# Will this change to a Trainium2 kernel pass its check?

The kernel runs 3 model parts in a row (gemma270, modernb, openelm) on the 8 cores of one Trainium2 chip. It is written with Tile and Bass and kept as a source tree under src/, which a build step joins into one file. The check builds it, runs it in the instruction-level simulator with the race detector on, and compares the outputs with a reference. The source before the change passes.

## The change

~~~diff
--- a/src/common/exchange.py
+++ b/src/common/exchange.py
@@ -1,8 +1,8 @@
 from contextlib import contextmanager
 from src.common.hw import ALL_CORES
 @contextmanager
-def opened(core, outs, sems):
-    with core.tc.collective(replica_groups=ALL_CORES, shared_outs=[o[:] for o in outs], sems=sems) as cc:
+def opened(core, outs, sems, stream=None):
+    with core.tc.collective(replica_groups=ALL_CORES, shared_outs=[o[:] for o in outs], sems=sems, stream=stream) as cc:
         yield cc
 def gather(core, cc, slot, sends, whole):
     total = 0
--- a/src/common/order.py
+++ b/src/common/order.py
@@ -6,6 +6,9 @@
     info = mybir.DependencyInfo(mybir.DependencyClass.NoSync, mybir.DependencyReason.DATA)
     for e in earlier:
         core.tc.add_manual_dep(ins_of(later), ins_of(e).name, info, reason="order set by hand")
+def as_written(core, *engines):
+    names = {"PE": mybir.EngineType.PE, "DVE": mybir.EngineType.DVE, "ACT": mybir.EngineType.Activation, "Pool": mybir.EngineType.Pool, "SP": mybir.EngineType.SP}
+    return core.tc.manual_schedule(engines={names[e] for e in engines})
 @contextmanager
 def behind(core, *earlier):
     with ExitStack() as stack:
--- a/src/common/rope.py
+++ b/src/common/rope.py
@@ -1,10 +1,10 @@
-from src.common.hw import ALU, F32, P
-def pair_tables(core, c, s, cos, sin, lo, hi, scale=1.0):
-    v = core.nc.gpsimd
-    v.tensor_scalar(c[:, 0, :], cos, lo, scale, ALU.mult, ALU.mult)
-    v.tensor_scalar(c[:, 1, :], cos, hi, scale, ALU.mult, ALU.mult)
-    v.tensor_scalar(s[:, 0, :], sin, hi, -scale, ALU.mult, ALU.mult)
-    v.tensor_scalar(s[:, 1, :], sin, lo, scale, ALU.mult, ALU.mult)
+from src.common.hw import ACT, ALU, F32, P
+def pair_tables(core, c, s, cos, sin, lo, hi, on_act=False):
+    for out, x, gain in ((c[:, 0, :], cos, lo), (s[:, 0, :], sin, hi), (c[:, 1, :], cos, hi), (s[:, 1, :], sin, lo)):
+        if on_act:
+            core.nc.scalar.activation(out, x, ACT.Copy, scale=gain)
+        else:
+            core.nc.gpsimd.tensor_scalar(out, x, gain, 1.0, ALU.mult, ALU.mult)
 def turn_key(core, out, x, c, s, r, n):
     v = core.nc.vector
     a = core.tmp("work_a", [P, 2, n], F32)
@@ -12,7 +12,8 @@
     v.tensor_tensor(a[:], x, c, ALU.mult)
     for e in range(2):
         v.tensor_tensor(b[:, e, :], x[:, 1 - e, :], s[:, e, :], ALU.mult)
-    v.tensor_tensor(a[:], a[:], b[:], ALU.add)
+    for e, op in enumerate((ALU.subtract, ALU.add)):
+        v.tensor_tensor(a[:, e, :], a[:, e, :], b[:, e, :], op)
     v.tensor_tensor(out[:], a[:], r[:].unsqueeze(1).to_broadcast([P, 2, n]), ALU.mult)
 def turn_queries(core, rows, x, c, s, heads, n):
     v = core.nc.vector
@@ -22,8 +23,8 @@
     v.tensor_tensor(a[:], x, c.unsqueeze(1).to_broadcast([P, heads, 2, n]), ALU.mult)
     for e in range(2):
         v.tensor_tensor(b[:, :, e, :], x[:, :, 1 - e, :], s[:, e, :].unsqueeze(1).to_broadcast(shape), ALU.mult)
-    for e in range(2):
+    for e, op in enumerate((ALU.subtract, ALU.add)):
         split = lambda t: t[:, :, e, :].rearrange("p h (b q) -> p h b q", q=32)
-        done = v.tensor_tensor(rows(e), split(a), split(b), ALU.add)
+        done = v.tensor_tensor(rows(e), split(a), split(b), op)
     return done
 
--- a/src/common/stream.py
+++ b/src/common/stream.py
@@ -1,4 +1,4 @@
-from concourse import mybir
+from src.common.order import as_written
 RING = 6
 class Stream:
     def __init__(self, core):
@@ -22,7 +22,7 @@
         self.into(t, source if isinstance(source, list) else [((slice(0, parts),), source)])
         self.tiles[name] = t
     def run(self, loads):
-        with self.core.tc.manual_schedule(engines={mybir.EngineType.SP}):
+        with as_written(self.core, "SP"):
             for x in loads:
                 self.into(*x) if len(x) == 2 else self.load(*x)
     def hold(self, *tiles):
--- a/src/gemma270/ffn.py
+++ b/src/gemma270/ffn.py
@@ -2,29 +2,34 @@
 from src.common.matmul import cols, project
 from src.gemma270.config import DIM_TILES, HIDDEN_BANKS, HIDDEN_TILES
 from src.gemma270.project import output_bank
-def ffn(core, i, g):
-    nc, s, w, n = core.nc, f"g{i}.", core.stream, g.size
-    h, hid = core.tile(s + "h2" + g.tag), core.tile(s + "hid" + g.tag)
-    acc, sums = output_bank(core, g)
-    def down(f):
+class Ffn:
+    def __init__(self, core, i, g):
+        self.core, self.i, self.g = core, i, g
+        self.acc, self.sums = output_bank(core, g)
+        self.last = None
+    def down(self, f):
+        core, s, n = self.core, f"g{self.i}.", self.g.size
+        hid, w = core.tile(s + "hid" + self.g.tag), core.stream[f"{s}w_down{f // 4}"]
         for o in range(DIM_TILES):
             start, stop = f == 0 and o == 0, f == HIDDEN_TILES - 1
-            done = nc.tensor.matmul(acc[:, o, :], w[f"{s}w_down{f // 4}"][:, f % 4, cols(o)], hid[:, f, :], start=start, stop=stop, skip_group_check=True)
-        return done
-    step = g.hidden_step
-    for j, first in enumerate(range(0, HIDDEN_TILES, step)):
-        ps = core.arena.bank(HIDDEN_BANKS[j % 2], [step * 2 * n])[:, 0 : step * 2 * n].rearrange("p (f j n) -> p f j n", f=step, j=2)
-        for f in range(step):
-            c, at = (first + f) // 4, cols((first + f) % 4)
-            project(core, ps[:, f, 0, :], w[f"{s}w_gate{c}"], at, h, DIM_TILES)
-            project(core, ps[:, f, 1, :], w[f"{s}w_up{c}"], at, h, DIM_TILES)
-        a = core.tmp("act", [P, step, n], BF16, 2)
-        core.act(a[:], ps[:, :, 0, :], ACT.Gelu_apprx_tanh)
-        nc.vector.tensor_tensor(hid[:, first : first + step, :], a[:], ps[:, :, 1, :], ALU.mult)
-        for f in range(first - step, first):
-            if f >= 0:
-                down(f)
-    for f in range(HIDDEN_TILES - step, HIDDEN_TILES):
-        done = down(f)
-    return acc, sums, done
+            self.last = core.nc.tensor.matmul(self.acc[:, o, :], w[:, f % 4, cols(o)], hid[:, f, :], start=start, stop=stop, skip_group_check=True)
+    def run(self, first, last):
+        core, s, n, step = self.core, f"g{self.i}.", self.g.size, self.g.hidden_step
+        h, hid = core.tile(s + "h2" + self.g.tag), core.tile(s + "hid" + self.g.tag)
+        for t in range(first, last, step):
+            ps = core.arena.bank(HIDDEN_BANKS[t // step % 2], [step * 2 * n])[:, 0 : step * 2 * n].rearrange("p (f j n) -> p f j n", f=step, j=2)
+            for f in range(step):
+                c, at = (t + f) // 4, cols((t + f) % 4)
+                project(core, ps[:, f, 0, :], core.stream[f"{s}w_gate{c}"], at, h, DIM_TILES)
+                project(core, ps[:, f, 1, :], core.stream[f"{s}w_up{c}"], at, h, DIM_TILES)
+            a = core.tmp("act", [P, step, n], BF16, 2)
+            core.act(a[:], ps[:, :, 0, :], ACT.Gelu_apprx_tanh)
+            core.nc.vector.tensor_tensor(hid[:, t : t + step, :], a[:], ps[:, :, 1, :], ALU.mult)
+            for f in range(t - step, t):
+                if f >= 0:
+                    self.down(f)
+        if last == HIDDEN_TILES:
+            for f in range(HIDDEN_TILES - step, HIDDEN_TILES):
+                self.down(f)
+        return self
 
--- a/src/gemma270/plan.py
+++ b/src/gemma270/plan.py
@@ -1,7 +1,7 @@
 from src.common.arena import Buf
 from src.common.hw import BF16, F32, I32
 from src.common.stream import rows_of
-from src.gemma270.config import DIM_TILES, GROUPS, HIDDEN_TILES, LAYERS, TOKENS
+from src.gemma270.config import A, DIM_TILES, GROUPS, HIDDEN_TILES, LAYERS, TOKENS
 STAGES = ["g0.preA", "g0.preB", "g0.attA", "g0.outA", "g0.ffnA", "g0.attB", "g0.postA", "g1.preA", "g0.outB", "g0.ffnB"]
 STAGES += ["g1.attA", "g1.outA", "g1.preB", "g1.ffnA", "g1.attB", "g1.postA", "g1.outB", "g1.ffnB", "g1.postB"]
 def buffers():
@@ -23,6 +23,7 @@
             b.append(Buf(f"g{i}.{kind}", [2, n], F32, f"g{i}.preA" if i == 0 else "g0.ffnA", f"g{i}.preB"))
         for g in GROUPS:
             s, t, m = f"g{i}.", g.tag, g.size
+            end = "attB" if g is A else "ffnB"
             b += [
                 Buf(s + "h" + t, [DIM_TILES, m], BF16, s + "pre" + t, s + "pre" + t),
                 Buf(s + "k" + t, [2, m], BF16, s + "pre" + t, s + "att" + t),
@@ -33,8 +34,8 @@
                 Buf(s + "keys" + t, [8, 2, m], BF16, s + "pre" + t, s + "attB"),
                 Buf(s + "vals" + t, [g.key_tiles, 256], BF16, s + "pre" + t, s + "attB"),
                 Buf(s + "mix" + t, [2, 4, m], BF16, s + "att" + t, s + "out" + t),
-                Buf(s + "h2" + t, [DIM_TILES, m], BF16, s + "out" + t, s + "ffn" + t),
-                Buf(s + "hid" + t, [HIDDEN_TILES, m], BF16, s + "ffn" + t, s + "ffn" + t),
+                Buf(s + "h2" + t, [DIM_TILES, m], BF16, s + "out" + t, s + end),
+                Buf(s + "hid" + t, [HIDDEN_TILES, m], BF16, s + "ffn" + t, s + end),
             ]
     return b
 def weights(ins, i):
--- a/src/gemma270/qkv.py
+++ b/src/gemma270/qkv.py
@@ -2,29 +2,37 @@
 from src.common.arena import view
 from src.common.hw import ACT
 from src.common.matmul import chain, cols, project
+from src.common.order import as_written
 from src.gemma270.config import DIM, DIM_TILES, EPS, G_A, G_KN, G_QN, HEAD, KEY_BANK, QUERY_BANKS, VALUE_BANK
-def tables(core, i):
+def tables(core, i, kinds="kq", on_act=False):
     s = f"g{i}."
     cos, sin = core.tile("g.cos"), core.tile("g.sin")
-    for kind, first in (("k", G_KN), ("q", G_QN)):
+    for kind in kinds:
+        first = G_KN if kind == "k" else G_QN
         lo, hi = core.gain(first + 2 * i), core.gain(first + 2 * i + 1)
-        rope.pair_tables(core, core.tile(f"{s}{kind}c"), core.tile(f"{s}{kind}s"), cos[:], sin[:], lo, hi)
-def keys(core, i, g, h):
+        rope.pair_tables(core, core.tile(f"{s}{kind}c"), core.tile(f"{s}{kind}s"), cos[:], sin[:], lo, hi, on_act)
+def keys_values(core, i, g):
+    s, n, w = f"g{i}.", g.size, core.stream
+    x, h, k, v = (core.tile(t + g.tag) for t in ("g.x", s + "h", s + "k", s + "v"))
+    all_keys, all_vals = core.tile(s + "keys" + g.tag), core.tile(s + "vals" + g.tag)
+    with exchange.opened(core, [all_keys, all_vals], 2, stream=g.tag) as cc, as_written(core, "PE"):
+        r = norms.rms(core, core.arena.bank(g.sum_bank, [n]), x[:], DIM_TILES, n, DIM, EPS)
+        norms.scale_columns(core, h, x, lambda t: core.gain(G_A + 5 * i + t), r, DIM_TILES)
+        ps = view(core.arena.bank(KEY_BANK, [2 * n]), 2, n)
+        for e in range(2):
+            project(core, ps[:, e, :], w[s + "w_k"], cols(e), h, DIM_TILES)
+        ps_v = core.arena.bank(VALUE_BANK, [256])
+        chain(core, ps_v[0:n, 0:256], [(h[:, d, :], w[s + "w_v"][:, d, :]) for d in range(DIM_TILES)])
+        r = norms.rms(core, core.arena.bank(g.sum_bank, [n]), ps, 2, n, HEAD, EPS)
+        c, sn = (core.tile(f"{s}k{t}")[:, :, g.cols] for t in "cs")
+        rope.turn_key(core, k, ps, c, sn, r, n)
+        exchange.gather(core, cc, 0, [(all_keys[:].rearrange("p r e n -> p r (e n)"), k[:].rearrange("p e n -> p (e n)"), "R p f -> S p R f", None)], all_keys)
+        core.nc.scalar.copy(v[:], ps_v[0:n, 0:256])
+        exchange.gather(core, cc, 1, [(all_vals[:], v[:], "R (j i) e -> S (R i) j e", dict(i=16))], all_vals)
+        return cc.last_trigger
+def queries(core, i, g):
     s, n = f"g{i}.", g.size
-    ps = view(core.arena.bank(KEY_BANK, [2 * n]), 2, n)
-    for e in range(2):
-        project(core, ps[:, e, :], core.stream[s + "w_k"], cols(e), h, DIM_TILES)
-    r = norms.rms(core, core.arena.bank(g.sum_bank, [n]), ps, 2, n, HEAD, EPS)
-    c, sn = (core.tile(f"{s}k{x}")[:, :, g.cols] for x in "cs")
-    rope.turn_key(core, core.tile(s + "k" + g.tag), ps, c, sn, r, n)
-def values(core, i, g, h):
-    s, n = f"g{i}.", g.size
-    ps = core.arena.bank(VALUE_BANK, [256])
-    chain(core, ps[0:n, 0:256], [(h[:, d, :], core.stream[s + "w_v"][:, d, :]) for d in range(DIM_TILES)])
-    core.nc.scalar.copy(core.tile(s + "v" + g.tag)[:], ps[0:n, 0:256])
-def queries(core, i, g, h):
-    s, n = f"g{i}.", g.size
-    q, sq = core.tile(s + "q" + g.tag), core.tile(s + "qsq" + g.tag)
+    h, q, sq = (core.tile(s + t + g.tag) for t in ("h", "q", "qsq"))
     heads = 512 // (2 * n)
     c, sn = (core.tile(f"{s}q{x}")[:, :, g.cols] for x in "cs")
     for j, first in enumerate(range(0, 4, heads)):
@@ -46,17 +54,4 @@
         flat = lambda e: sq[:, e, b].rearrange("p h q -> p (h q)")
         chain(core, sums[:, b : b + 1], [(flat(e), core.tile("ones")[:, 0:1]) for e in range(2)])
     norms.rstd(core, sums[:, 0 : g.blocks], HEAD, EPS, out=core.tile(s + "rq" + g.tag))
-def qkv(core, i, g):
-    s, n = f"g{i}.", g.size
-    x, h = core.tile("g.x" + g.tag), core.tile(s + "h" + g.tag)
-    all_keys, all_vals = core.tile(s + "keys" + g.tag), core.tile(s + "vals" + g.tag)
-    with exchange.opened(core, [all_keys, all_vals], 2) as cc:
-        r = norms.rms(core, core.arena.bank(g.sum_bank, [n]), x[:], DIM_TILES, n, DIM, EPS)
-        norms.scale_columns(core, h, x, lambda t: core.gain(G_A + 5 * i + t), r, DIM_TILES)
-        keys(core, i, g, h)
-        flat = core.tile(s + "k" + g.tag)[:].rearrange("p e n -> p (e n)")
-        exchange.gather(core, cc, 0, [(all_keys[:].rearrange("p r e n -> p r (e n)"), flat, "R p f -> S p R f", None)], all_keys)
-        values(core, i, g, h)
-        exchange.gather(core, cc, 1, [(all_vals[:], core.tile(s + "v" + g.tag)[:], "R (j i) e -> S (R i) j e", dict(i=16))], all_vals)
-        return queries(core, i, g, h)
 
--- a/src/modernb/qkv.py
+++ b/src/modernb/qkv.py
@@ -2,6 +2,7 @@
 from src.common.arena import view
 from src.common.hw import ACT, ALU, BF16, F32, P
 from src.common.matmul import chain, cols, project
+from src.common.order import as_written
 from src.modernb.config import DIM_TILES, G_A, TOKENS
 from src.modernb.norm import layer_norm
 def take(core):
@@ -29,7 +30,7 @@
     nc, w = core.nc, core.stream
     h, k, v, q = core.tile("m.h"), core.tile("m.k"), core.tile("m.v"), core.tile("m.q")
     keys, vals = core.tile("m.keys"), core.tile("m.vals")
-    with exchange.opened(core, [keys, vals], 2) as cc:
+    with exchange.opened(core, [keys, vals], 2) as cc, as_written(core, "PE"):
         nc.gpsimd.memset(q[:], 0.0)
         take(core)
         layer_norm(core, h, core.tile("m.x"), core.tile("m.xb"), G_A, (6, 7))
--- a/src/schedule.py
+++ b/src/schedule.py
@@ -1,10 +1,11 @@
 from src.common import consts, core as core_module
 from src.common.arena import Arena, Buf
 from src.common.hw import BF16, F32
-from src.common.order import behind
+from src.common.order import as_written, behind
 from src.common.stream import Stream
-from src.gemma270 import attend as g_attend, config as g_config, ffn as g_ffn, load as g_load, output as g_output, plan as g_plan, project as g_project, qkv as g_qkv
+from src.gemma270 import attend as g_attend, config as g_config, load as g_load, output as g_output, plan as g_plan, project as g_project, qkv as g_qkv
 from src.gemma270.config import A, B
+from src.gemma270.ffn import Ffn
 from src.modernb import attend as m_attend, config as m_config, ffn as m_ffn, load as m_load, output as m_output, plan as m_plan, project as m_project, qkv as m_qkv
 from src.openelm import attend as o_attend, cache as o_cache, config as o_config, ffn as o_ffn, output as o_output, plan as o_plan, project as o_project, qkv as o_qkv
 STAGES = ["load"] + g_plan.STAGES[:2] + ["late"] + g_plan.STAGES[2:]
@@ -56,36 +57,45 @@
 def gemma(core):
     keys, _ = o_plan.cache(core)
     first, rest = g_plan.weights(core.ins, 0)[4:6], g_plan.weights(core.ins, 0)[6:]
-    g_qkv.tables(core, 0)
-    _, turned = g_qkv.qkv(core, 0, A)
+    g_qkv.tables(core, 0, "k", on_act=True)
+    g_qkv.keys_values(core, 0, A)
     core.stream.run(first)
     core.stream.hold(core.tile("g0.keysA"), core.tile("g0.valsA"))
     core.stream.run([*rest, *g_plan.weights(core.ins, 1), keys, *m_plan.weights(core.ins)])
-    with behind(core, turned):
+    sent = g_qkv.keys_values(core, 0, B)
+    g_qkv.tables(core, 0, "q", on_act=True)
+    with as_written(core, "PE"):
+        _, turned = g_qkv.queries(core, 0, A)
+        last = g_qkv.queries(core, 0, B)
+    with behind(core, turned, sent):
         g_load.mask(core)
-    last = g_qkv.qkv(core, 0, B)
-    with behind(core, *last):
+    with behind(core, *last, sent):
         late(core)
     ffn_b = None
     for i in range(2):
-        with behind(core, *([ffn_b[2]] if i else [])):
+        with behind(core, *([ffn_b.last] if i else [])):
             g_attend.attend(core, i, A)
         g_project.project_out(core, i, A)
         if i:
-            g_project.add_normed(core, B, *ffn_b[:2], g_config.G_M2 + 5 * (i - 1))
-            g_qkv.qkv(core, i, B)
-        ffn_a = g_ffn.ffn(core, i, A)
-        with behind(core, ffn_a[2]):
+            g_project.add_normed(core, B, ffn_b.acc, ffn_b.sums, g_config.G_M2 + 5 * (i - 1))
+            g_qkv.keys_values(core, i, B)
+            g_qkv.queries(core, i, B)
+        split = 0 if i else 8
+        ffn_a = Ffn(core, i, A).run(0, split or 16)
+        with behind(core, *([ffn_a.last] if ffn_a.last else [])):
             g_attend.attend(core, i, B)
-        g_project.add_normed(core, A, *ffn_a[:2], g_config.G_M2 + 5 * i)
+        if split:
+            ffn_a.run(split, 16)
+        g_project.add_normed(core, A, ffn_a.acc, ffn_a.sums, g_config.G_M2 + 5 * i)
         if i == 0:
             g_qkv.tables(core, 1)
-            g_qkv.qkv(core, 1, A)
+            g_qkv.keys_values(core, 1, A)
+            g_qkv.queries(core, 1, A)
         else:
             g_output.finish(core, A)
         g_project.project_out(core, i, B)
-        ffn_b = g_ffn.ffn(core, i, B)
-    g_project.add_normed(core, B, *ffn_b[:2], g_config.G_M2 + 5)
+        ffn_b = Ffn(core, i, B).run(0, 16)
+    g_project.add_normed(core, B, ffn_b.acc, ffn_b.sums, g_config.G_M2 + 5)
     g_output.finish(core, B)
     g_output.send(core, A, (4, 5))
     g_output.store(core, A)
~~~

## Review

The diff adds stream names to exchanges, moves query work out of them, splits one feed-forward pass and lengthens h2 and hid. How does src/schedule.py place stages and order these parts now?

~~~text
$ cat -n src/schedule.py | sed -n '1,80p'
1	from src.common import consts, core as core_module
2	from src.common.arena import Arena, Buf
3	from src.common.hw import BF16, F32
4	from src.common.order import behind
5	from src.common.stream import Stream
6	from src.gemma270 import attend as g_attend, config as g_config, ffn as g_ffn, load as g_load, output as g_output, plan as g_plan, project as g_project, qkv as g_qkv
7	from src.gemma270.config import A, B
8	from src.modernb import attend as m_attend, config as m_config, ffn as m_ffn, load as m_load, output as m_output, plan as m_plan, project as m_project, qkv as m_qkv
9	from src.openelm import attend as o_attend, cache as o_cache, config as o_config, ffn as o_ffn, output as o_output, plan as o_plan, project as o_project, qkv as o_qkv
10	STAGES = ["load"] + g_plan.STAGES[:2] + ["late"] + g_plan.STAGES[2:]
11	STAGES += ["o.cache", "m.qkv", "m.att", "m.out", "m.ffn", "o.qkv", "o.att", "o.out", "o.ffn", "end"]
12	def buffers():
13	    shared = [
14	        Buf("tables", [132], F32, "load", "late"),
15	        Buf("gain_rows", [128], BF16, "load", "load", parts=18),
16	        Buf("gain_rows2", [128], BF16, "load", "late", parts=70),
17	        Buf("gains", [88], F32, "load", "end"),
18	        Buf("ident", [128], BF16, "load", "end"),
19	        Buf("ones", [128], BF16, "load", "end"),
20	        Buf("head_ones", [128], BF16, "load", "end"),
21	        Buf("turn", [128], BF16, "late", "end"),
22	        Buf("owner", [4], BF16, "late", "end"),
23	        Buf("where", [2], F32, "load", "late"),
24	        Buf("eps", [8], F32, "load", "end"),
25	    ]
26	    return shared + g_plan.buffers() + m_plan.buffers() + o_plan.buffers()
27	def scale_gains(core, parts):
28	    g = core.tile("gains")
29	    for first, count, scale, shift in parts:
30	        consts.affine(core, g[:, first : first + count], g[:, first : first + count], scale, shift)
31	def begin(core):
32	    core.act.want("Exp")
33	    consts.make(core)
34	    x, turn = g_load.loads(core)
35	    gains = core.tile("gain_rows")
36	    for place, src in consts.gain_pieces(0, g_config.early_gains(core.ins)):
37	        core.nc.scalar.dma_start(out=gains[place], in_=src)
38	    consts.where(core)
39	    weights = g_plan.weights(core.ins, 0)
40	    core.stream.run([x, weights[0], turn, *weights[1:4], *late_loads(core)])
41	    g_load.x_to_columns(core)
42	    consts.gain_columns(core, gains, 0, 18)
43	    root = 640.0**0.5
44	    scale_gains(core, [(g_config.G_A, 10, root, root), (g_config.G_KN, 4, 16.0, 0.0)])
45	    g_load.turns_to_columns(core)
46	def late_loads(core):
47	    rows = g_config.late_gains(core.ins) + m_config.gain_rows(core.ins) + o_config.gain_rows(core.ins)
48	    return [(core.tile("gain_rows2"), consts.gain_pieces(18, rows)), m_load.loads(core), consts.table_load(core)]
49	def late(core):
50	    consts.gain_columns(core, core.tile("gain_rows2"), 18, 88)
51	    root = 640.0**0.5
52	    scale_gains(core, [(g_config.G_A2, 30, root, root), (m_config.G_A, 24, 768.0**0.5, 0.0), (o_config.G_M, 12, 1536.0**0.5, 0.0), (o_config.G_KN, 1, 8.0, 0.0)])
53	    consts.unpack_tables(core)
54	    m_load.to_columns(core)
55	    m_load.mask(core)
56	def gemma(core):
57	    keys, _ = o_plan.cache(core)
58	    first, rest = g_plan.weights(core.ins, 0)[4:6], g_plan.weights(core.ins, 0)[6:]
59	    g_qkv.tables(core, 0)
60	    _, turned = g_qkv.qkv(core, 0, A)
61	    core.stream.run(first)
62	    core.stream.hold(core.tile("g0.keysA"), core.tile("g0.valsA"))
63	    core.stream.run([*rest, *g_plan.weights(core.ins, 1), keys, *m_plan.weights(core.ins)])
64	    with behind(core, turned):
65	        g_load.mask(core)
66	    last = g_qkv.qkv(core, 0, B)
67	    with behind(core, *last):
68	        late(core)
69	    ffn_b = None
70	    for i in range(2):
71	        with behind(core, *([ffn_b[2]] if i else [])):
72	            g_attend.attend(core, i, A)
73	        g_project.project_out(core, i, A)
74	        if i:
75	            g_project.add_normed(core, B, *ffn_b[:2], g_config.G_M2 + 5 * (i - 1))
76	            g_qkv.qkv(core, i, B)
77	        ffn_a = g_ffn.ffn(core, i, A)
78	        with behind(core, ffn_a[2]):
79	            g_attend.attend(core, i, B)
80	        g_project.add_normed(core, A, *ffn_a[:2], g_config.G_M2 + 5 * i)
~~~

The old order finished the A queries before pre B, and STAGES places g0.preA before g0.preB and late. Which tiles of pre A end at pre A and can share bytes with those of pre B?

~~~text
$ cat -n src/gemma270/plan.py | sed -n '1,75p'
1	from src.common.arena import Buf
2	from src.common.hw import BF16, F32, I32
3	from src.common.stream import rows_of
4	from src.gemma270.config import DIM_TILES, GROUPS, HIDDEN_TILES, LAYERS, TOKENS
5	STAGES = ["g0.preA", "g0.preB", "g0.attA", "g0.outA", "g0.ffnA", "g0.attB", "g0.postA", "g1.preA", "g0.outB", "g0.ffnB"]
6	STAGES += ["g1.attA", "g1.outA", "g1.preB", "g1.ffnA", "g1.attB", "g1.postA", "g1.outB", "g1.ffnB", "g1.postB"]
7	def buffers():
8	    n = TOKENS
9	    b = [
10	        Buf("g.x_rows", [2, 640], BF16, "load", "load", parts=80),
11	        Buf("g.turn_rows", [2, 2, 128], BF16, "load", "load", parts=80),
12	        Buf("g.cos", [n], F32, "load", "g1.preA"),
13	        Buf("g.sin", [n], F32, "load", "g1.preA"),
14	        Buf("g.key_pos", [256], I32, "g0.preB", "g0.preB"),
15	        Buf("g.mask", [256], BF16, "g0.preB", "g1.attB"),
16	        Buf("g.y", [DIM_TILES, n], BF16, "g1.postA", "m.out"),
17	    ]
18	    for g in GROUPS:
19	        b.append(Buf("g.x" + g.tag, [DIM_TILES, g.size], F32, "load", "g1.post" + g.tag))
20	        b.append(Buf("g.y_rows" + g.tag, [2, 640], BF16, "g1.postA", "m.out", parts=g.size // 2))
21	    for i in range(LAYERS):
22	        for kind in ("qc", "qs", "kc", "ks"):
23	            b.append(Buf(f"g{i}.{kind}", [2, n], F32, f"g{i}.preA" if i == 0 else "g0.ffnA", f"g{i}.preB"))
24	        for g in GROUPS:
25	            s, t, m = f"g{i}.", g.tag, g.size
26	            b += [
27	                Buf(s + "h" + t, [DIM_TILES, m], BF16, s + "pre" + t, s + "pre" + t),
28	                Buf(s + "k" + t, [2, m], BF16, s + "pre" + t, s + "att" + t),
29	                Buf(s + "v" + t, [256], BF16, s + "pre" + t, s + "att" + t, parts=m),
30	                Buf(s + "q" + t, [2, g.blocks, 4, 32], BF16, s + "pre" + t, s + "att" + t),
31	                Buf(s + "qsq" + t, [2, g.blocks, 4, 32], BF16, s + "pre" + t, s + "att" + t),
32	                Buf(s + "rq" + t, [g.blocks], F32, s + "att" + t, s + "att" + t),
33	                Buf(s + "keys" + t, [8, 2, m], BF16, s + "pre" + t, s + "attB"),
34	                Buf(s + "vals" + t, [g.key_tiles, 256], BF16, s + "pre" + t, s + "attB"),
35	                Buf(s + "mix" + t, [2, 4, m], BF16, s + "att" + t, s + "out" + t),
36	                Buf(s + "h2" + t, [DIM_TILES, m], BF16, s + "out" + t, s + "ffn" + t),
37	                Buf(s + "hid" + t, [HIDDEN_TILES, m], BF16, s + "ffn" + t, s + "ffn" + t),
38	            ]
39	    return b
40	def weights(ins, i):
41	    w = lambda name: ins[f"gemma270_{name}"][i]
42	    s = f"g{i}."
43	    loads = [
44	        (s + "w_k", rows_of(w("w_k"), 5), [5, 256]),
45	        (s + "w_v", rows_of(w("w_v"), 5), [5, 256]),
46	        (s + "w_q", rows_of(w("w_q"), 5), [5, 1024]),
47	        (s + "w_o", rows_of(w("w_o"), 8), [8, 640]),
48	    ]
49	    for c in range(4):
50	        cols = slice(512 * c, 512 * c + 512)
51	        loads.append((f"{s}w_gate{c}", rows_of(w("w_gate")[:, cols], 5), [5, 512]))
52	        loads.append((f"{s}w_up{c}", rows_of(w("w_up")[:, cols], 5), [5, 512]))
53	        loads.append((f"{s}w_down{c}", rows_of(w("w_down")[cols, :], 4), [4, 640]))
54	    return loads
~~~

How does the arena place tiles and banks?

~~~text
$ cat -n src/common/arena.py | sed -n '1,80p'
1	from src.common.hw import BANK_BYTES, BANK_F32, BF16, F32, P, width
2	SBUF_BYTES = 207 * 1024
3	SCRATCH_BYTES = 29 * 1024
4	class Buf:
5	    def __init__(self, name, shape, dtype, first, last, parts=P):
6	        self.name, self.shape, self.dtype, self.first, self.last, self.parts = name, list(shape), dtype, first, last, parts
7	        size = width(dtype)
8	        for n in shape:
9	            size *= n
10	        self.bytes = -(-size // 32) * 32
11	        self.offset = None
12	def lay_out(bufs, stages):
13	    order = {s: i for i, s in enumerate(stages)}
14	    top, done = 0, []
15	    for b in sorted(bufs, key=lambda b: -b.bytes):
16	        lo, hi = order[b.first], order[b.last]
17	        assert lo <= hi, b.name
18	        near = sorted((d for d in done if order[d.first] <= hi and order[d.last] >= lo), key=lambda d: d.offset)
19	        at = 0
20	        for d in near:
21	            if at + b.bytes <= d.offset:
22	                break
23	            at = max(at, d.offset + d.bytes)
24	        b.offset = at
25	        done.append(b)
26	        top = max(top, at + b.bytes)
27	    return top
28	class Arena:
29	    def __init__(self, tc, stack, bufs, stages):
30	        self.bufs = {b.name: b for b in bufs}
31	        assert len(self.bufs) == len(bufs)
32	        self.fixed = lay_out(bufs, stages)
33	        self.ring_bytes = (SBUF_BYTES - SCRATCH_BYTES - self.fixed) // 64 * 64
34	        print("bytes: fixed", self.fixed, "ring", self.ring_bytes)
35	        assert self.ring_bytes > 0
36	        self.sbuf = stack.enter_context(tc.sbuf_pool(name="arena", bufs=1))
37	        self.psum = stack.enter_context(tc.psum_pool(name="banks", bufs=1))
38	        self.at = 0
39	        self.count = 0
40	        self.tiles = {}
41	    def tile(self, name):
42	        if name not in self.tiles:
43	            b = self.bufs[name]
44	            self.tiles[name] = self.sbuf.tile([b.parts, *b.shape], b.dtype, name=f"a_{b.name}", tag=f"a_{b.name}", offset=b.offset)
45	        return self.tiles[name]
46	    def chunk(self, name, shape, dtype=BF16, parts=P):
47	        size = width(dtype)
48	        for n in shape:
49	            size *= n
50	        size = -(-size // 64) * 64
51	        if self.at + size > self.ring_bytes:
52	            self.at = 0
53	        at, self.at = self.at, self.at + size
54	        return self.sbuf.tile([parts, *shape], dtype, name=f"w_{name}", tag=f"w_{name}", offset=self.fixed + at)
55	    def bank(self, first, shape, dtype=F32, parts=P):
56	        size = width(dtype)
57	        for n in shape:
58	            size *= n
59	        banks = -(-size // BANK_BYTES)
60	        assert first + banks <= 8
61	        self.count += 1
62	        whole = self.psum.tile([P, banks * BANK_F32 * 4 // width(dtype)], dtype, name=f"b{first}_{self.count}", tag=f"b{first}_{self.count}", offset=first * BANK_BYTES)
63	        return whole
64	def view(tile, *dims, parts=P, start=0):
65	    n = 1
66	    for d in dims:
67	        n *= d
68	    flat = tile[0:parts, start : start + n]
69	    if len(dims) == 1:
70	        return flat
71	    names = "abcd"[: len(dims)]
72	    return flat.rearrange(f"p ({' '.join(names)}) -> p {' '.join(names)}", **dict(zip(names, dims)))
~~~

The plan lets g0.hA end at g0.preA, while lay_out gives bytes to any tile whose stages do not meet. Which callers in all of src use the rope helpers whose sign convention changes?

~~~text
$ grep -rnE 'rope|pair_tables|turn_key\(|turn_queries\(|manual_schedule|DependencyInfo' src
src/common/stream.py:25:        with self.core.tc.manual_schedule(engines={mybir.EngineType.SP}):
src/common/order.py:6:    info = mybir.DependencyInfo(mybir.DependencyClass.NoSync, mybir.DependencyReason.DATA)
src/common/rope.py:2:def pair_tables(core, c, s, cos, sin, lo, hi, scale=1.0):
src/common/rope.py:8:def turn_key(core, out, x, c, s, r, n):
src/common/rope.py:17:def turn_queries(core, rows, x, c, s, heads, n):
src/gemma270/qkv.py:1:from src.common import exchange, norms, rope
src/gemma270/qkv.py:11:        rope.pair_tables(core, core.tile(f"{s}{kind}c"), core.tile(f"{s}{kind}s"), cos[:], sin[:], lo, hi)
src/gemma270/qkv.py:19:    rope.turn_key(core, core.tile(s + "k" + g.tag), ps, c, sn, r, n)
src/gemma270/qkv.py:39:        turned = rope.turn_queries(core, lambda e: rows(q, e), ps, c, sn, heads, n)
~~~

What group sizes, key tiles, banks and steps does the gemma configuration give?

~~~text
$ cat -n src/gemma270/config.py | sed -n '1,60p'
1	LAYERS = 2
2	DIM_TILES = 5
3	DIM = 640
4	HEADS = 4
5	HEAD = 256
6	HIDDEN_TILES = 16
7	EPS = 1e-6
8	TOKENS = 160
9	class Group:
10	    def __init__(self, tag, first, size, hidden_step, **banks):
11	        self.tag, self.first, self.size = tag, first, size
12	        self.cols = slice(first, first + size)
13	        self.blocks = size // 32
14	        self.first_block = first // 32
15	        self.key_tiles = size // 16
16	        self.hidden_step = hidden_step
17	        self.score_banks, self.turn_banks, self.mix_bank = banks["scores"], banks["turn"], banks["mix"]
18	        self.out_bank, self.sum_bank = banks["out"], banks["sums"]
19	A = Group("A", 0, 64, 4, scores=(4, 5), turn=(0, 7), mix=6, out=3, sums=3)
20	B = Group("B", 64, 96, 2, scores=(4, 5, 6, 7), turn=(0, 1), mix=2, out=2, sums=1)
21	GROUPS = (A, B)
22	HIDDEN_BANKS = (0, 1)
23	KEY_BANK, VALUE_BANK, QUERY_BANKS = 4, 5, (6, 7)
24	G_A, G_QN, G_KN, G_A2, G_M, G_M2 = 0, 10, 14, 18, 28, 38
25	def gain_row(ins, name, first, count):
26	    return ins[f"gemma270_{name}"].rearrange("l (k p) -> (l k) p", p=128), first, count, 1
27	def early_gains(ins):
28	    return [gain_row(ins, *x) for x in (("g_a", G_A, 10), ("g_kn", G_KN, 4), ("g_qn", G_QN, 4))]
29	def late_gains(ins):
30	    return [gain_row(ins, *x) for x in (("g_a2", G_A2, 10), ("g_m", G_M, 10), ("g_m2", G_M2, 10))]
~~~

The grep showed the rope helpers used in gemma270/qkv.py alone, and the groups are 64 and 96 tokens. In src/gemma270/qkv.py, which tiles and banks do the query steps read and write, and where did they stand inside the old exchange?

~~~text
$ cat -n src/gemma270/qkv.py | sed -n '1,62p'
1	from src.common import exchange, norms, rope
2	from src.common.arena import view
3	from src.common.hw import ACT
4	from src.common.matmul import chain, cols, project
5	from src.gemma270.config import DIM, DIM_TILES, EPS, G_A, G_KN, G_QN, HEAD, KEY_BANK, QUERY_BANKS, VALUE_BANK
6	def tables(core, i):
7	    s = f"g{i}."
8	    cos, sin = core.tile("g.cos"), core.tile("g.sin")
9	    for kind, first in (("k", G_KN), ("q", G_QN)):
10	        lo, hi = core.gain(first + 2 * i), core.gain(first + 2 * i + 1)
11	        rope.pair_tables(core, core.tile(f"{s}{kind}c"), core.tile(f"{s}{kind}s"), cos[:], sin[:], lo, hi)
12	def keys(core, i, g, h):
13	    s, n = f"g{i}.", g.size
14	    ps = view(core.arena.bank(KEY_BANK, [2 * n]), 2, n)
15	    for e in range(2):
16	        project(core, ps[:, e, :], core.stream[s + "w_k"], cols(e), h, DIM_TILES)
17	    r = norms.rms(core, core.arena.bank(g.sum_bank, [n]), ps, 2, n, HEAD, EPS)
18	    c, sn = (core.tile(f"{s}k{x}")[:, :, g.cols] for x in "cs")
19	    rope.turn_key(core, core.tile(s + "k" + g.tag), ps, c, sn, r, n)
20	def values(core, i, g, h):
21	    s, n = f"g{i}.", g.size
22	    ps = core.arena.bank(VALUE_BANK, [256])
23	    chain(core, ps[0:n, 0:256], [(h[:, d, :], core.stream[s + "w_v"][:, d, :]) for d in range(DIM_TILES)])
24	    core.nc.scalar.copy(core.tile(s + "v" + g.tag)[:], ps[0:n, 0:256])
25	def queries(core, i, g, h):
26	    s, n = f"g{i}.", g.size
27	    q, sq = core.tile(s + "q" + g.tag), core.tile(s + "qsq" + g.tag)
28	    heads = 512 // (2 * n)
29	    c, sn = (core.tile(f"{s}q{x}")[:, :, g.cols] for x in "cs")
30	    for j, first in enumerate(range(0, 4, heads)):
31	        ps = core.arena.bank(QUERY_BANKS[j], [heads * 2 * n])[:, 0 : heads * 2 * n].rearrange("p (h e n) -> p h e n", h=heads, e=2)
32	        for a in range(heads):
33	            for e in range(2):
34	                done = project(core, ps[:, a, e, :], core.stream[s + "w_q"], cols(2 * (first + a) + e), h, DIM_TILES)
35	        part = slice(first, first + heads)
36	        rows = lambda t, e: t[:, e, :, part, :].rearrange("p b h q -> p h b q")
37	        for e in range(2):
38	            core.nc.scalar.activation(rows(sq, e), ps[:, :, e, :].rearrange("p h (b q) -> p h b q", q=32), ACT.Square)
39	        turned = rope.turn_queries(core, lambda e: rows(q, e), ps, c, sn, heads, n)
40	    return done, turned
41	def row_scales(core, i, g):
42	    s = f"g{i}."
43	    sq = core.tile(s + "qsq" + g.tag)
44	    sums = core.arena.bank(g.sum_bank, [g.blocks])
45	    for b in range(g.blocks):
46	        flat = lambda e: sq[:, e, b].rearrange("p h q -> p (h q)")
47	        chain(core, sums[:, b : b + 1], [(flat(e), core.tile("ones")[:, 0:1]) for e in range(2)])
48	    norms.rstd(core, sums[:, 0 : g.blocks], HEAD, EPS, out=core.tile(s + "rq" + g.tag))
49	def qkv(core, i, g):
50	    s, n = f"g{i}.", g.size
51	    x, h = core.tile("g.x" + g.tag), core.tile(s + "h" + g.tag)
52	    all_keys, all_vals = core.tile(s + "keys" + g.tag), core.tile(s + "vals" + g.tag)
53	    with exchange.opened(core, [all_keys, all_vals], 2) as cc:
54	        r = norms.rms(core, core.arena.bank(g.sum_bank, [n]), x[:], DIM_TILES, n, DIM, EPS)
55	        norms.scale_columns(core, h, x, lambda t: core.gain(G_A + 5 * i + t), r, DIM_TILES)
56	        keys(core, i, g, h)
57	        flat = core.tile(s + "k" + g.tag)[:].rearrange("p e n -> p (e n)")
58	        exchange.gather(core, cc, 0, [(all_keys[:].rearrange("p r e n -> p r (e n)"), flat, "R p f -> S p R f", None)], all_keys)
59	        values(core, i, g, h)
60	        exchange.gather(core, cc, 1, [(all_vals[:], core.tile(s + "v" + g.tag)[:], "R (j i) e -> S (R i) j e", dict(i=16))], all_vals)
61	        return queries(core, i, g, h)
~~~

By lay_out, g0.keysB, 3072 bytes, lies at offset 0, while g0.hA meets stage g0.preA alone and also fits at offset 0. Which pages in docs describe explicit offsets?

~~~text
$ grep -rnE 'offset=|releas|overlapping|stale|deadlock' docs
(library or docs, not printed)
~~~

The search pointed to docs/trainium-docs/programming-models/02-tile.md line 48 on explicit offsets. What does that section say of a use of an earlier tile after an overlapping one is written?

~~~text
$ cat -n docs/trainium-docs/programming-models/02-tile.md | sed -n '44,68p'
(library or docs, not printed)
~~~

Docs line 48 says a tile's first write waits for the last use of tiles written earlier on its bytes, so g0.keysB would wait for the g0.hA reads. In src/modernb/qkv.py, in what written order do the PE instructions of the new region use their banks and tiles?

~~~text
$ cat -n src/modernb/qkv.py | sed -n '1,60p'
1	from src.common import exchange
2	from src.common.arena import view
3	from src.common.hw import ACT, ALU, BF16, F32, P
4	from src.common.matmul import chain, cols, project
5	from src.modernb.config import DIM_TILES, G_A, TOKENS
6	from src.modernb.norm import layer_norm
7	def take(core):
8	    y = core.tile("g.y")[:].rearrange("p k (i s) -> p k i s", s=2)[:, :, 0:TOKENS, 1]
9	    x, xb = core.tile("m.x"), core.tile("m.xb")
10	    for dst in (x, xb):
11	        core.nc.vector.tensor_copy(dst[:, 0:5, :], y)
12	        core.nc.vector.tensor_copy(dst[:, 5, :], y[:, 0, :])
13	def turned(core, name, bank, weight, h, scale):
14	    nc = core.nc
15	    shape = [P, DIM_TILES, TOKENS]
16	    ps = view(core.arena.bank(bank, [384]), DIM_TILES, TOKENS)
17	    for o in range(DIM_TILES):
18	        project(core, ps[:, o, :], weight, cols(o), h, DIM_TILES)
19	    x = core.tmp("m_raw", shape, BF16)
20	    nc.scalar.activation(x[:], ps, ACT.Copy, scale=scale)
21	    ps2 = view(core.arena.bank(bank + 1, [384]), DIM_TILES, TOKENS)
22	    nc.tensor.matmul(ps2.rearrange("p k n -> p (k n)"), core.tile("turn")[:], x[:].rearrange("p k n -> p (k n)"), start=True, stop=True)
23	    a, b = core.tmp("work_a", shape, F32), core.tmp("work_b", shape, F32)
24	    spread = lambda t: core.tile(t)[:].unsqueeze(1).to_broadcast(shape)
25	    nc.vector.tensor_tensor(a[:], x[:], spread("m.cos"), ALU.mult)
26	    nc.vector.tensor_tensor(b[:], ps2, spread("m.sin"), ALU.mult)
27	    return a, b
28	def qkv(core):
29	    nc, w = core.nc, core.stream
30	    h, k, v, q = core.tile("m.h"), core.tile("m.k"), core.tile("m.v"), core.tile("m.q")
31	    keys, vals = core.tile("m.keys"), core.tile("m.vals")
32	    with exchange.opened(core, [keys, vals], 2) as cc:
33	        nc.gpsimd.memset(q[:], 0.0)
34	        take(core)
35	        layer_norm(core, h, core.tile("m.x"), core.tile("m.xb"), G_A, (6, 7))
36	        a, b = turned(core, "k", 0, w["m.w_k"], h, 1.0)
37	        nc.vector.tensor_tensor(k[:], a[:], b[:], ALU.add)
38	        flat = lambda t: t.rearrange("p r k n -> p r (k n)")
39	        exchange.gather(core, cc, 0, [(flat(keys[:]), k[:].rearrange("p k n -> p (k n)"), "R p f -> S p R f", None)], keys)
40	        ps = core.arena.bank(2, [1024])
41	        for half in range(2):
42	            chain(core, ps[0:TOKENS, 512 * half : 512 * half + 384], [(h[:, d, :], w["m.w_v"][:, d, 384 * half : 384 * half + 384]) for d in range(DIM_TILES)])
43	            nc.scalar.copy(v[:, 384 * half : 384 * half + 384], ps[0:TOKENS, 512 * half : 512 * half + 384])
44	        exchange.gather(core, cc, 1, [(vals[:], v[:], "R (j i) e -> S (R i) j e", dict(i=16))], vals)
45	        a, b = turned(core, "q", 4, w["m.w_q"], h, 0.125)
46	        for half in range(2):
47	            rows = slice(64 * half, 64 * half + 64)
48	            nc.vector.tensor_tensor(q[rows, :, half, :], a[rows], b[rows], ALU.add)
~~~

In src/gemma270/attend.py, which banks and tiles does attend for B use while the half-finished feed-forward pass of A keeps bank 3?

~~~text
$ cat -n src/gemma270/attend.py | sed -n '1,70p'
1	from src.common import softmax
2	from src.common.arena import view
3	from src.common.hw import ALU, BF16, P
4	from src.common.matmul import chain
5	from src.gemma270.config import A, B
6	from src.gemma270.qkv import row_scales
7	BANK_KEYS = 512
8	def key_tile(j):
9	    return (A, j) if j < A.key_tiles else (B, j - A.key_tiles)
10	def scores(core, i, g, b):
11	    s = f"g{i}."
12	    q = core.tile(s + "q" + g.tag)[:, :, b - g.first_block]
13	    n = 256 * (b + 1)
14	    out = []
15	    for first in range(0, n, BANK_KEYS):
16	        size = min(BANK_KEYS, n - first)
17	        masked = first + size == n
18	        owner, j = key_tile(first // P)
19	        keys = core.tile(s + "keys" + owner.tag)
20	        pick = lambda e: keys[:, :, e, 16 * j : 16 * j + size // 8].rearrange("p r (j i) -> p j r i", i=16)
21	        ps = core.arena.bank(g.score_banks[core.scores % len(g.score_banks)], [size])
22	        core.scores += 1
23	        for e in range(2):
24	            core.nc.tensor.matmul(ps[:, 0:size], q[:, e].rearrange("p h q -> p (h q)"), pick(e), start=e == 0, stop=e == 1 and not masked)
25	        if masked:
26	            core.nc.tensor.matmul(ps[:, size - 256 : size], core.tile("ident")[:], core.tile("g.mask")[:], start=False, stop=True)
27	        out.append(ps[:, 0:size])
28	    return out
29	def mix(core, i, g, b, p, diag):
30	    nc, s = core.nc, f"g{i}."
31	    tiles = 2 * (b + 1)
32	    inverse = softmax.spread_inverse(core, core.arena.bank(g.turn_banks[core.turns % 2], [P]), diag)
33	    core.turns += 1
34	    pt = core.tmp("turned", [P, 10, P], BF16)
35	    for first in range(0, tiles, 4):
36	        size = min(4, tiles - first)
37	        ps = view(core.arena.bank(g.turn_banks[core.turns % 2], [512], BF16), 4, P)
38	        for j in range(size):
39	            nc.tensor.transpose(ps[:, j, :], p[:, (first + j) * P : (first + j + 1) * P], core.tile("ident")[:])
40	        copy = nc.vector.tensor_copy if core.turns % 3 == 2 else nc.scalar.copy
41	        copy(pt[:, first : first + size, :], ps[:, 0:size, :])
42	        core.turns += 1
43	    ps = view(core.arena.bank(g.mix_bank, [256]), 2, P)
44	    for e in range(2):
45	        pairs = []
46	        for j in range(tiles):
47	            owner, t = key_tile(j)
48	            pairs.append((core.tile(s + "vals" + owner.tag)[:, t, e * P : (e + 1) * P], pt[:, j, :]))
49	        chain(core, ps[:, e, :], pairs)
50	    first = 32 * (b - g.first_block)
51	    out = core.tile(s + "mix" + g.tag)[:, :, :, first : first + 32]
52	    rows = lambda t: t.rearrange("p (h q) -> p h q", h=4)
53	    for e in range(2):
54	        nc.vector.tensor_tensor(out[:, e], rows(ps[:, e, :]), rows(inverse), ALU.mult)
55	def attend(core, i, g):
56	    row_scales(core, i, g)
57	    core.turns = core.scores = 0
58	    waiting = None
59	    rq = core.tile(f"g{i}.rq{g.tag}")
60	    for b in range(g.first_block, g.first_block + g.blocks):
61	        parts = scores(core, i, g, b)
62	        p = core.tmp("probs", [P, 1280], BF16)
63	        outs = [p[:, BANK_KEYS * c : BANK_KEYS * c + x.shape[1]] for c, x in enumerate(parts)]
64	        inv = softmax.exponentials(core, outs, parts, rq[:, b - g.first_block : b - g.first_block + 1])
65	        diag = softmax.scaled_identity(core, inv, P)
66	        if waiting:
67	            mix(core, i, g, *waiting)
68	        waiting = (b, p, diag)
69	    mix(core, i, g, *waiting)
~~~

How do output_bank and add_normed in src/gemma270/project.py place acc and sums of A and use bank 3?

~~~text
$ cat -n src/gemma270/project.py | sed -n '1,40p'
1	from src.common import norms
2	from src.common.arena import view
3	from src.common.hw import ALU, F32, P
4	from src.common.matmul import chain, cols
5	from src.gemma270.config import DIM, DIM_TILES, EPS, G_A2, G_M
6	def output_bank(core, g):
7	    n = g.size
8	    bank = core.arena.bank(g.out_bank, [DIM_TILES * n])
9	    own = g.sum_bank == g.out_bank
10	    return view(bank, DIM_TILES, n), bank[:, DIM_TILES * n : (DIM_TILES + 1) * n] if own else None
11	def add_normed(core, g, ps, sums, first_gain):
12	    n, x, v = g.size, core.tile("g.x" + g.tag), core.nc.vector
13	    sums = core.arena.bank(g.sum_bank, [n]) if sums is None else sums
14	    r = norms.rms(core, sums, ps, DIM_TILES, n, DIM, EPS)
15	    z = core.tmp("work_a", [P, DIM_TILES, n], F32)
16	    v.tensor_tensor(z[:], ps, r[:].unsqueeze(1).to_broadcast([P, DIM_TILES, n]), ALU.mult)
17	    for k in range(DIM_TILES):
18	        v.scalar_tensor_tensor(x[:, k, :], z[:, k, :], core.gain(first_gain + k), x[:, k, :], ALU.mult, ALU.add)
19	def project_out(core, i, g):
20	    s, n = f"g{i}.", g.size
21	    m, w = core.tile(s + "mix" + g.tag), core.stream[s + "w_o"]
22	    ps, sums = output_bank(core, g)
23	    for o in range(DIM_TILES):
24	        chain(core, ps[:, o, :], [(w[:, 2 * a + e, cols(o)], m[:, e, a, :]) for a in range(4) for e in range(2)])
25	    add_normed(core, g, ps, sums, G_A2 + 5 * i)
26	    x = core.tile("g.x" + g.tag)
27	    r = norms.rms(core, core.arena.bank(g.sum_bank, [n]), x[:], DIM_TILES, n, DIM, EPS)
28	    norms.scale_columns(core, core.tile(s + "h2" + g.tag), x, lambda t: core.gain(G_M + 5 * i + t), r, DIM_TILES)
~~~

Attend for B uses banks 4 to 7, 0, 1 and 2, and output_bank puts A in bank 3. src/modernb/qkv.py line 20 uses ACT.Copy with a float scale. Does the changed kernel build, run without a race and match the reference?

## Verdict

1. The change moves the A queries behind the B keys and values, splits feed-forward A around attend B, names streams A and B and fixes PE orders.
2. Heaviest risk: plan.py line 27 ends g0.hA at g0.preA. By lay_out g0.keysB (8*2*96*2 = 3072 bytes) lies at 0, and g0.hA (5*64*2 = 640) at 0 as well, since g0.keysA and g0.valsA lie at 6144 and 8192. Formerly the queries were the last to read g0.hA, before pre B. 02-tile.md line 48 makes the first write of g0.keysB wait for the last use of g0.hA. The PE work of B reads g0.hB and no g0.keysB, so the signal likely waits for the A queries without a cycle.
3. Split: acc and sums of A keep bank 3; attend B takes 4 to 7, 0, 1, 2 and sums 1. h2 and hid of A now reach attB, so their bytes stay.
4. Rope: the sign leaves the sine table and returns as subtract for half 0; the callers are all in gemma270/qkv.py. Values agree.
5. Streams: open, likely harmless.
6. PE order in modernb writes each producer before its reader; banks are distinct.
7. Copy with a gain column as scale is open, likely accepted.

Forecast: passes.

## The check

~~~text
tile_stack_gemma270_modernb_openelm.py: 41 modules, 1356 lines
Relative error of output 0 in the simulator: 5.320e-03
Relative error of output 1 in the simulator: 6.143e-03
Relative error of output 2 in the simulator: 6.526e-03
1 passed
~~~

## What the pass rests on

The changed kernel passed. The longer life of g0.hidA moved g0.mixB off its bytes. In src/common/softmax.py, does the inverse that mix multiplies by stay in a turn bank?

~~~text
$ cat -n src/common/softmax.py | sed -n '1,50p'
1	from src.common.hw import ACT, ALU, AX, BF16, F32, P
2	def row_shift(core, parts, scale):
3	    nc, rows, n = core.nc, parts[0].shape[0], len(parts)
4	    tops = core.tmp("tops", [P, 4], F32, 3)
5	    for c, x in enumerate(parts):
6	        nc.vector.tensor_reduce(tops[0:rows, c : c + 1], x, AX.X, ALU.max, negate=True)
7	    top, last = tops[0:rows, 0:1], tops[0:rows, n - 1 : n]
8	    if n == 3:
9	        nc.vector.tensor_tensor(top, top, tops[0:rows, 1:2], ALU.min)
10	    if n == 1 and scale is None:
11	        return top
12	    shift = core.tmp("shift", [P, 1], F32, 3)[0:rows]
13	    if scale is None:
14	        nc.vector.tensor_tensor(shift, top, last, ALU.min)
15	    elif n == 1:
16	        nc.vector.tensor_tensor(shift, top, scale, ALU.mult)
17	    else:
18	        nc.vector.scalar_tensor_tensor(shift, top, last, scale, ALU.min, ALU.mult)
19	    return shift
20	def exponentials(core, outs, parts, scale=None):
21	    nc, rows, n = core.nc, parts[0].shape[0], len(parts)
22	    shift = row_shift(core, parts, scale)
23	    totals = core.tmp("totals", [P, 4], F32, 3)
24	    inv = core.tmp("inv", [P, 1], F32, 3)
25	    for c, (out, x) in enumerate(zip(outs, parts)):
26	        core.act(out, x, ACT.Exp, bias=shift, scale=1.0 if scale is None else scale, accum_out=totals[0:rows, c : c + 1])
27	    total = totals[0:rows, 0:1]
28	    if n > 1:
29	        total = totals[0:rows, 3:4]
30	        nc.vector.tensor_reduce(total, totals[0:rows, 0:n], AX.X, ALU.add)
31	    nc.vector.reciprocal(inv[0:rows], total)
32	    return inv
33	def scaled_identity(core, inv, rows):
34	    d = core.tmp("diag", [P, P], BF16, 3)
35	    core.nc.gpsimd.tensor_scalar(d[0:rows, 0:rows], core.tile("ident")[0:rows, 0:rows], inv[0:rows, 0:1], 1.0, ALU.mult, ALU.mult)
36	    return d
37	def spread_inverse(core, ps, diag):
38	    out = core.tmp("inverse", [P, P], F32)
39	    core.nc.tensor.matmul(ps[:, 0:P], core.tile("ones")[:], diag[:], start=True, stop=True)
40	    core.nc.scalar.copy(out[:], ps[:, 0:P])
41	    return out[:]
~~~

No: spread_inverse copies from the turn bank to a tmp tile, so the bank is freed by that copy. The DVE writes of g0.mixB read this tmp. Does the kernel still build when g0.hidA ends at g0.ffnA again?

In src/gemma270/plan.py the new end stage keeps g0.hidA (16*64*2 = 2048 bytes, placed at 10240) live through attB, so lay_out puts g0.mixB (1536 bytes, stages attB to outB) elsewhere. With the old end, g0.mixB falls on 10240. Its first write in attend B must then wait for the down products of the second half of A, whose hidden banks 0 and 1 wait for the turn banks of attend B. Later blocks there need bank 2, which the waiting mix write holds. Tile's scheduler should report this cycle as a deadlock at the build.

~~~diff
--- a/src/gemma270/plan.py
+++ b/src/gemma270/plan.py
@@ -35,7 +35,7 @@
                 Buf(s + "vals" + t, [g.key_tiles, 256], BF16, s + "pre" + t, s + "attB"),
                 Buf(s + "mix" + t, [2, 4, m], BF16, s + "att" + t, s + "out" + t),
                 Buf(s + "h2" + t, [DIM_TILES, m], BF16, s + "out" + t, s + end),
-                Buf(s + "hid" + t, [HIDDEN_TILES, m], BF16, s + "ffn" + t, s + end),
+                Buf(s + "hid" + t, [HIDDEN_TILES, m], BF16, s + "ffn" + t, s + "ffn" + t),
             ]
     return b
 def weights(ins, i):
~~~

A deadlock at the build is likely: the scheduler should stop with g0.mixB waiting for the release of g0.hidA, while feed-forward A waits for bank 0 or 1 held by attend B. The 8 cores should never run.

~~~text
tile_stack_gemma270_modernb_openelm.py: 41 modules, 1356 lines
E   concourse.bass_interp.DeadlockException: Deadlock detected!
E   Tile a_g1.keysA_1362 (needed by I-1364, InstRemoteDMABroadcastHostgenTriggerAnt from src/common/exchange.py:5) is waiting for a slot of tag 'a_g1.keysA' (without tag= or offset=, a tile's tag is its name) of pool 'arena' (bufs=1); live tiles on the bytes of that tag's free slots: a_g0.keysA_238.
E   Tile a_g1.valsA_1363 (needed by I-1364, InstRemoteDMABroadcastHostgenTriggerAnt from src/common/exchange.py:5) is waiting for a slot of tag 'a_g1.valsA' (without tag= or offset=, a tile's tag is its name) of pool 'arena' (bufs=1); live tiles on the bytes of that tag's free slots: a_g0.valsA_239.
E   Tile w_o.v_past_3213 (needed by I-4561, InstRemoteWaitInc from src/common/stream.py:14) is waiting for a slot of tag 'w_o.v_past' (without tag= or offset=, a tile's tag is its name) of pool 'arena' (bufs=1); live tiles on the bytes of that tag's free slots: w_g1.w_down0_401, w_g1.w_gate1_406, w_g1.w_up0_396.
E   Tile w_g1.w_gate3_436 (needed by I-4506, InstRemoteWaitInc from src/common/stream.py:14) is waiting for a slot of tag 'w_g1.w_gate3' (without tag= or offset=, a tile's tag is its name) of pool 'arena' (bufs=1); live tiles on the bytes of that tag's free slots: w_g0.w_o_154.
E   Tile a_g0.rqB_994 (needed by I-998, InstActivation from src/common/acttable.py:15) is waiting for a slot of tag 'a_g0.rqB' (without tag= or offset=, a tile's tag is its name) of pool 'arena' (bufs=1); live tiles on the bytes of that tag's free slots: a_g0.hidA_877.
E   Tile b4_42_1072 (needed by I-1073, InstMatmult from src/gemma270/attend.py:24) is waiting for a slot of tag 'b4_42' (without tag= or offset=, a tile's tag is its name) of pool 'banks' (bufs=1); live tiles on the bytes of that tag's free slots: b4_34_999.
E   Tile b5_43_1075 (needed by I-1076, InstMatmult from src/gemma270/attend.py:24) is waiting for a slot of tag 'b5_43' (without tag= or offset=, a tile's tag is its name) of pool 'banks' (bufs=1); live tiles on the bytes of that tag's free slots: b5_35_1002.
E   Tile b6_44_1078 (needed by I-1079, InstMatmult from src/gemma270/attend.py:24) is waiting for a slot of tag 'b6_44' (without tag= or offset=, a tile's tag is its name) of pool 'banks' (bufs=1); live tiles on the bytes of that tag's free slots: b6_36_1020.
E   If tiles on the same bytes must be live at the same time, give one of them other bytes, for example with offset= or a larger ring window.
Core 0 deadlocked waiting for tile slot a_g1.keysA_1362 (space=SB, bytes=262144, tag=Some("a_g1.keysA_arena_95")) in I-1364
Core 0 deadlocked waiting for tile slot a_g1.valsA_1363 (space=SB, bytes=262144, tag=Some("a_g1.valsA_arena_95")) in I-1364
Core 0 deadlocked waiting for tile slot w_o.v_past_3213 (space=SB, bytes=1310720, tag=Some("w_o.v_past_arena_95")) in I-4561
Core 0 deadlocked waiting for tile slot w_g1.w_gate3_436 (space=SB, bytes=655360, tag=Some("w_g1.w_gate3_arena_95")) in I-4506
Core 0 deadlocked waiting for tile slot a_g0.rqB_994 (space=SB, bytes=4096, tag=Some("a_g0.rqB_arena_95")) in I-998
Core 0 deadlocked waiting for tile slot b4_42_1072 (space=PSUM, bytes=262144, tag=Some("b4_42_banks_98")) in I-1073
Core 0 deadlocked waiting for tile slot b5_43_1075 (space=PSUM, bytes=262144, tag=Some("b5_43_banks_98")) in I-1076
Core 0 deadlocked waiting for tile slot b6_44_1078 (space=PSUM, bytes=262144, tag=Some("b6_44_banks_98")) in I-1079
(cores stuck: [0]; every core's waits and its program are in check.log)
1 failed
~~~

## Why

In src/gemma270/plan.py the change lets g0.hidA end at g0.attB, so lay_out keeps its bytes apart from tiles of that stage while attend B is written between the halves of Ffn. With the old end, g0.ffnA, Tile's scheduler stopped the build: g0.rqB, used in attend B, waited for bytes on which g0.hidA was live. The runs do not isolate the longer g0.h2A, the streams, the PE orders or the late reads of g0.hA.

The try's forecast of a deadlock was right, but it named g0.mixB; the printed waiter on g0.hidA is g0.rqB.

In these runs the kernel held where g0.hidA's bytes were kept from attend B's tiles or all of feed-forward A was written before attend B, and failed where neither was so.

Read before the verdict: src/schedule.py:1-80, src/gemma270/plan.py:1-75, src/common/arena.py:1-80, src/gemma270/config.py:1-60, src/gemma270/qkv.py:1-62, docs/trainium-docs/programming-models/02-tile.md:44-68, src/modernb/qkv.py:1-60, src/gemma270/attend.py:1-70, src/gemma270/project.py:1-40.
